# Will this change to a Trainium2 kernel pass its check?

The kernel runs 3 model parts in a row (bertl, olmo1, exaone) on the 8 cores of one Trainium2 chip. It is written with Tile and Bass and kept as a source tree under src/, which a build step joins into one file. The check builds it, runs it in the instruction-level simulator with the race detector on, and compares the outputs with a reference. The source before the change passes.

## The change

~~~diff
--- a/src/bertl/load.py
+++ b/src/bertl/load.py
@@ -10,15 +10,16 @@
     ins = inputs(cx)
     tokens = ins["x"].rearrange("(j p) d -> j p d", p=P)
     for j in range(SEGMENTS * TILES):
-        cx.stream.load(f"b_x.{j}", tokens[j])
+        cx.stream.load(f"b_x.{j}", tokens[j], short=False)
         if j == TILES - 1:
             for n in "qkv":
-                cx.stream.load(f"b_w{n}", rows(ins[f"w_{n}"], KD))
+                cx.stream.load(f"b_w{n}", rows(ins[f"w_{n}"], KD), short=False)
             columns(cx, "b_qvec16", VEC, {n: ins[n] for n in ("b_q", "b_k", "b_v")})
     columns(cx, "b_fvec16", VEC, {n: ins[n] for n in ("b_up", "g_a", "b_a")})
 def o_weights(cx):
     ins = inputs(cx)
-    cx.stream.load("b_wo", ins["w_o"].rearrange("(r p) n -> p r n", p=P))
+    blocks = ins["w_o"].rearrange("(r p) n -> r p n", p=P)
+    cx.stream.load("b_wo", *[((slice(None), r), blocks[r]) for r in range(CORES)])
     for n in ("g_a", "b_a", "g_m", "b_m"):
         cx.stream.load("b_" + n.replace("_", ""), ins[n].partition_broadcast(MINE))
 def ffn_weights(cx):
--- a/src/common/stream.py
+++ b/src/common/stream.py
@@ -22,7 +22,7 @@
             self.pace(section)
             for part in parts:
                 at, src = part if isinstance(part, tuple) else ((slice(None),), part)
-                self.cx.nc.sync.dma_start(out=t[at], in_=src, max_dma_last_dim=SHORT if self.paced and short else None).then_inc(sem, 16)
+                self.cx.nc.sync.dma_start(out=t[at], in_=src, max_dma_last_dim=SHORT if short else None).then_inc(sem, 16)
         return t
 def columns(cx, name, at, vecs):
     parts = []
--- a/src/olmo1/finish.py
+++ b/src/olmo1/finish.py
@@ -17,7 +17,7 @@
             nc.vector.tensor_tensor(y1_in(cx, j)[:OWN, at], bank[:], cx.t["o_rows"][:, j - 1, at], ALU.add)
         else:
             y1 = cx.arena.slot("o_sum")[:OWN, :]
-            (nc.vector.tensor_copy, nc.scalar.copy)[n % 2](y1, bank[:])
+            nc.scalar.copy(y1, bank[:])
             cx.ex.gather(cx.y1[:, :, at], y1, "R i n -> S R i n")
     if j:
         tile = y1_in(cx, j)
--- a/src/schedule.py
+++ b/src/schedule.py
@@ -47,8 +47,8 @@
     warm(cx, 7)
     consts.build(cx)
     b_load.first(cx)
+    b_load.o_weights(cx)
     o_load.qkv_weights(cx)
-    b_load.o_weights(cx)
     b_load.ffn_weights(cx)
     o_load.tables(cx)
     o_load.vectors(cx)
@@ -94,7 +94,7 @@
     f0, n0 = b_finish.run(cx, 0), o_entry.norm(cx, 0)
     cx.enter("d1")
     d1 = b_ffn.down(cx, 1, ("act", "act"))
-    for stage in (f0, d1, f0, n0, d1, d1, n0):
+    for stage in (f0, d1, f0, n0, d1, n0, d1):
         lead(stage, 1)
     cx.enter("qa")
     qkv0 = o_entry.qkv(cx, 0)
@@ -103,9 +103,10 @@
     o_load.gate_weights(cx, 1)
     lead(qkv0, 6)
     f1, n1 = b_finish.run(cx, 1), o_entry.norm(cx, 1)
-    lead(f1, 2)
+    lead(f1, 1)
+    drain(qkv0)
+    lead(f1, 1)
     lead(n1, 1)
-    drain(qkv0)
     cx.enter("qb")
     a0 = o_attention.run(cx, (0,))
     lead(a0, 1)
@@ -181,7 +182,7 @@
     yield from wait(2)
     for stage in (e_oproj.norm, e_ffn.gate, e_ffn.down):
         yield from stage(cx)
-    yield from wait(3)
+    yield from wait(4)
     yield from e_ffn.finish(cx)
 def wait(pieces):
     for _ in range(pieces):
~~~

## Review

The diff alters stream loads, a copy engine in finish.py and the stage order in schedule.py. In which order does src/schedule.py, up to line 80, enter sections, load weights and lead the stages?

~~~text
$ cat -n src/schedule.py | sed -n '1,80p'
1	from contextlib import ExitStack
2	from src.bertl import attention as b_attention
3	from src.bertl import ffn as b_ffn
4	from src.bertl import finish as b_finish
5	from src.bertl import load as b_load
6	from src.bertl import oproj as b_oproj
7	from src.bertl import plan as b_plan
8	from src.bertl import qkv as b_qkv
9	from src.common import act, consts, exchange, inbox
10	from src.common.context import Ctx
11	from src.common.dims import BF16, CORES, ENG
12	from src.common.matmul import warm
13	from src.common.order import drain, lead, some, weave
14	from src.exaone import attention as e_attention
15	from src.exaone import ffn as e_ffn
16	from src.exaone import keys as e_keys
17	from src.exaone import load as e_load
18	from src.exaone import oproj as e_oproj
19	from src.exaone import plan as e_plan
20	from src.exaone import qkv as e_qkv
21	from src.olmo1 import attention as o_attention
22	from src.olmo1 import entry as o_entry
23	from src.olmo1 import ffn as o_ffn
24	from src.olmo1 import finish as o_finish
25	from src.olmo1 import load as o_load
26	from src.olmo1 import norm as o_norm
27	from src.olmo1 import plan as o_plan
28	STAGES = ["start", "q0", "q1", "a1", "u0", "d0", "u1", "d1", "qa", "qb", "ab", "ga", "da", "gb0", "gb1", "gb2", "gb3", "db", "tail"]
29	RINGS = {"mm": [0, 1, 2], "up": [0, 1, 2, 5], "ln": [3, 4], "pv": [5], "sc": [3, 4], "tp": [6, 7], "l3": [5, 6, 7]}
30	IN_ORDER = {ENG.PE, ENG.Activation, ENG.DVE, ENG.Pool, ENG.SP}
31	def plan():
32	    return inbox.plan("start", "tail") + consts.plan("start", "tail") + b_plan.buffers() + o_plan.buffers() + e_plan.buffers()
33	def run(tc, ins, outs):
34	    with ExitStack() as stack:
35	        cx = Ctx(tc, ins, outs, stack, plan(), STAGES, RINGS)
36	        cx.y0 = [tc.nc.dram_tensor(f"y0_{s}", [CORES, 48, 1024], BF16) for s in range(2)]
37	        cx.y1 = tc.nc.dram_tensor("y1_0", [CORES, 16, 2048], BF16)
38	        drams = [d[:, :, :] for d in [*cx.y0, cx.y1]]
39	        stack.enter_context(exchange.opened(cx, inbox.SIZES, drams, 80))
40	        stack.enter_context(tc.manual_schedule(engines=IN_ORDER))
41	        first_layer(cx)
42	        second_layer(cx)
43	        both_last(cx)
44	def first_layer(cx):
45	    scalar, vector = cx.nc.scalar.copy, cx.nc.vector.tensor_copy
46	    act.want(cx, act.EXP)
47	    warm(cx, 7)
48	    consts.build(cx)
49	    b_load.first(cx)
50	    o_load.qkv_weights(cx)
51	    b_load.o_weights(cx)
52	    b_load.ffn_weights(cx)
53	    o_load.tables(cx)
54	    o_load.vectors(cx)
55	    cx.core = cx.nc.gpsimd.partition_id()
56	    b_load.residuals(cx, 0)
57	    b_load.residuals(cx, 1)
58	    consts.build_mine(cx)
59	    o_load.constants(cx)
60	    cx.enter("q0")
61	    qkv0 = b_qkv.run(cx, 0)
62	    lead(qkv0, 3)
63	    b_load.vectors(cx, "qvec", vector)
64	    drain(qkv0)
65	    cx.enter("q1")
66	    weave(b_attention.run(cx, 0), b_qkv.run(cx, 1))
67	    cx.enter("a1")
68	    drain(b_attention.run(cx, 1))
69	    b_load.vectors(cx, "fvec", scalar)
70	    drain(b_oproj.project(cx, 0))
71	    norm0, project1, norm1 = b_oproj.finish(cx, 0), b_oproj.project(cx, 1), b_oproj.finish(cx, 1)
72	    lead(norm0, 1)
73	    drain(o_load.turn_tables(cx))
74	    cx.enter("u0")
75	    drain(norm0, project1)
76	    lead(norm1, 1)
77	    fold = o_load.fold_qkv_weights(cx)
78	    scalar(cx.new("o_vec")[:], cx.t["o_vec16"][:])
79	    lead(fold, 2)
80	    up0 = b_ffn.up(cx, 0)
~~~

The loads and stages of the first layer were shown up to line 80; o_weights comes after qkv_weights before the change. In which order do lines 80 to 159 of src/schedule.py lead the stages?

~~~text
$ cat -n src/schedule.py | sed -n '80,159p'
80	    up0 = b_ffn.up(cx, 0)
81	    lead(up0, 2)
82	    drain(norm1)
83	    lead(up0, 2)
84	    o_load.gate_weights(cx, 0)
85	    drain(up0)
86	    cx.enter("d0")
87	    weave(b_ffn.down(cx, 0, ("dve", "act")), some(fold, 3))
88	    cx.enter("u1")
89	    up1 = b_ffn.up(cx, 1)
90	    weave(some(up1, 3), fold)
91	    drain(b_oproj.residual(cx, 0), b_oproj.residual(cx, 1), up1)
92	    act.want(cx, act.EXP)
93	def second_layer(cx):
94	    f0, n0 = b_finish.run(cx, 0), o_entry.norm(cx, 0)
95	    cx.enter("d1")
96	    d1 = b_ffn.down(cx, 1, ("act", "act"))
97	    for stage in (f0, d1, f0, n0, d1, d1, n0):
98	        lead(stage, 1)
99	    cx.enter("qa")
100	    qkv0 = o_entry.qkv(cx, 0)
101	    lead(qkv0, 1)
102	    o_load.o_weights(cx)
103	    o_load.gate_weights(cx, 1)
104	    lead(qkv0, 6)
105	    f1, n1 = b_finish.run(cx, 1), o_entry.norm(cx, 1)
106	    lead(f1, 2)
107	    lead(n1, 1)
108	    drain(qkv0)
109	    cx.enter("qb")
110	    a0 = o_attention.run(cx, (0,))
111	    lead(a0, 1)
112	    drain(n1, a0)
113	    qkv1, norm0 = o_entry.qkv(cx, 1), o_norm.run(cx, 0)
114	    lead(qkv1, 4)
115	    o_load.gate_weights(cx, 2)
116	    o_load.gate_weights(cx, 3)
117	    lead(qkv1, 2)
118	    lead(norm0, 2)
119	    drain(qkv1, norm0)
120	    cx.enter("ab")
121	    o_load.down_weights(cx, 0)
122	    a123, g0 = o_attention.run(cx, (1, 2, 3)), o_ffn.gate(cx, 0, ["ab", "ga", "ga", "ga"])
123	    lead(a123, 7)
124	    for _ in range(3):
125	        lead(g0, 1)
126	        lead(a123, 1)
127	    lead(g0, 1)
128	    cx.enter("ga")
129	    o_load.down_weights(cx, 1)
130	    e_load.past(cx, "k")
131	    lead(g0, 8)
132	    n1 = o_norm.run(cx, 1)
133	    lead(n1, 3)
134	    drain(g0, n1)
135	    e_load.vectors(cx)
136	    e_load.tables(cx)
137	    e_load.constants(cx)
138	def both_last(cx):
139	    cx.enter("da")
140	    d0, keys = o_ffn.down(cx, 0), e_keys.turn(cx)
141	    lead(d0, 2)
142	    weave(keys, d0)
143	    cx.enter("gb0")
144	    e_load.qkv_weights(cx)
145	    weave(second_group(cx), third_layer(cx))
146	    o_finish.store(cx, 3)
147	def second_group(cx):
148	    slots = ["gb0", "gb1", "gb2", "gb3"]
149	    gate = o_ffn.gate(cx, 1, slots)
150	    for s in range(4):
151	        for _ in range(4):
152	            next(gate)
153	            yield
154	        loads = {0: [lambda: e_load.past(cx, "v")], 1: [lambda: e_load.o_weights(cx)], 2: [lambda: e_load.gate_weights(cx, "gate")]}
155	        cx.enter((slots + ["db"])[s + 1])
156	        for load in loads.get(s, []):
157	            load()
158	        if s == 1:
159	            yield from o_finish.run(cx, 0)
~~~

The diff interleaves f1, n1 and qkv0 differently, all of which are built from src/bertl/finish.py and src/olmo1/entry.py. What does src/bertl/finish.py do between its yields?

~~~text
$ cat -n src/bertl/finish.py | sed -n '1,60p'
1	from src.bertl.config import EPS, HALF, MINE, TILES
2	from src.bertl.plan import part_in
3	from src.common.consts import fold_window
4	from src.common.dims import CORES, OWN
5	from src.common.matmul import accumulate_chunks, side_by_side
6	from src.common.norms import Layer
7	def run(cx, s):
8	    t = cx.t
9	    norm, banks = Layer(cx, f"b_n2.{s}"), side_by_side(cx, "ln", MINE, 2)
10	    halves = [slice(n * HALF, (n + 1) * HALF) for n in range(2)]
11	    steps = [(t["resid"][:], lambda n: t[f"b_x1.{s}"][:, halves[n]])]
12	    steps += [(fold_window(cx, j, MINE), lambda n, j=j: part_in(cx, s, j)[:, halves[n]]) for j in range(TILES)]
13	    accumulate_chunks(cx, banks, steps)
14	    for bank in banks:
15	        norm.feed(bank)
16	    yield
17	    norm.close(EPS)
18	    z, y0 = cx.new(f"b_z.{s}"), cx.new(f"b_y0.{s}")
19	    for at, bank in zip(halves, banks):
20	        norm.centre(z[:, at], bank, t["b_gm"][:, at])
21	    for at in halves:
22	        norm.scale(y0[:, at], z[:, at], t["b_bm"][:, at])
23	    yield
24	def output(cx, s):
25	    cx.ex.gather(cx.y0[s][:, :, :], cx.t[f"b_y0.{s}"][:], "R p n -> S R p n")
26	def store(cx, s):
27	    out = cx.outs[0].rearrange("(s j r i) n -> s j r i n", s=2, r=CORES, i=OWN)
28	    for j in range(TILES):
29	        cx.nc.sync.dma_start(out=out[s, j], in_=cx.y0[s][:, OWN * j : OWN * (j + 1), :])
~~~

The new order drains qkv0 before the last step of f1 and before n1. What tiles, banks and arena slots do norm and qkv in src/olmo1/entry.py use?

~~~text
$ cat -n src/olmo1/entry.py | sed -n '1,80p'
1	from src.common.dims import ALU, CORES, OWN, P
2	from src.common.matmul import accumulate, flip
3	from src.common.norms import Layer
4	from src.common.softmax import turn
5	from src.olmo1.config import E, EPS, GROUPS, HEADS, KHALF, SCALE, own, span
6	from src.olmo1.plan import ROWS, normed_in
7	def norm(cx, g):
8	    nc, x = cx.nc, cx.t[f"b_y0.{g}"]
9	    norm = Layer(cx, f"o_n1.{g}")
10	    for i in range(2):
11	        norm.feed(x[:, i * 512 : (i + 1) * 512])
12	    norm.close(EPS)
13	    n, nT = cx.new(f"o_n.{g}"), cx.new(f"o_nT.{g}")
14	    norm.norm(n[:], x[:])
15	    yield
16	    def out(bank, k0, c):
17	        nc.vector.tensor_copy(nT[:, k0 : k0 + c, :], bank[:, :, ROWS - own(g) :])
18	        cx.ex.gather(normed_in(cx, g, k0 // c), nT[:, k0 : k0 + c, :], "R p k t -> S p R k t")
19	    flip(cx, n, KHALF, ROWS, out, group=KHALF // 2)
20	    yield
21	def by_sender(ap):
22	    return ap.rearrange("p (j r i) -> p r j i", r=CORES, i=OWN)
23	def gathered(ap):
24	    return ap.rearrange("p (r j i) -> p r j i", r=CORES, i=OWN)
25	def qkv(cx, g):
26	    nc, t, at = cx.nc, cx.t, span(g)
27	    if g == 0:
28	        for n in ("o_qT", "o_kT", "o_v"):
29	            cx.new(n)
30	    width = at.stop - at.start
31	    late = []
32	    for h in range(HEADS):
33	        banks = [cx.bank("up", [P, width]) for _ in "qkv"]
34	        for half in range(2):
35	            every = normed_in(cx, g, half)
36	            for part, (n, scale) in enumerate((("o_qT", SCALE), ("o_kT", 1.0), ("o_v", 1.0))):
37	                cols = slice((part * HEADS + h) * E, (part * HEADS + h + 1) * E)
38	                pairs = [(t["o_wqkv"][:, half * KHALF // 2 + k, cols], every[:, :, k, :]) for k in range(KHALF // 2)]
39	                accumulate(cx, banks[part][:], pairs, first=half == 0, last=half == 1)
40	                if half:
41	                    raw = cx.arena.slot("o_raw")[:, :width]
42	                    nc.scalar.mul(by_sender(raw), gathered(banks[part]), scale)
43	                    late.append((n, raw, h))
44	                yield
45	                if len(late) > 1:
46	                    place(cx, g, *late.pop(0))
47	    place(cx, g, *late.pop(0))
48	    yield
49	def place(cx, g, n, raw, h):
50	    t, at = cx.t, span(g)
51	    if n == "o_v":
52	        tiles = slice(GROUPS[g][0], GROUPS[g][-1] + 1)
53	        turn(cx, raw, t[n][:, tiles, h * E : (h + 1) * E], len(GROUPS[g]), cx.nc.scalar.copy)
54	    else:
55	        rotate(cx, raw, t[n][:, h, at], at)
56	def rotate(cx, raw, dst, at):
57	    v, t = cx.nc.vector, cx.t
58	    width = at.stop - at.start
59	    turned, scaled = (cx.arena.slot(n)[:, :width] for n in ("o_turn", "o_scaled"))
60	    swapped = cx.bank("sc", [P, width])
61	    cx.nc.tensor.matmul(swapped[:], t["o_swap"][:], raw, start=True, stop=True)
62	    v.tensor_tensor(scaled, raw, t["o_cos"][:, at], ALU.mult)
63	    v.tensor_tensor(turned, swapped[:], t["o_sin"][:, at], ALU.mult)
64	    v.tensor_tensor(dst, scaled, turned, ALU.add)
~~~

Main hazard: RINGS at schedule.py line 29 puts both ln and sc on banks 3 and 4. src/bertl/finish.py holds what it takes from ln across its yield on line 16, while rotate in entry.py line 60 takes sc banks, now drained in between. Where is bank defined, and who else calls ln and sc?

~~~text
$ grep -rnE 'def bank|side_by_side|"ln"|"sc"|def slot|def flip|def enter|def new|class |def lead|def drain|"tp"' src
src/olmo1/norm.py:3:from src.common.matmul import accumulate_chunks, flip, side_by_side
src/olmo1/norm.py:15:        banks = side_by_side(cx, ("tp", "mm")[g], rows, per)
src/olmo1/attention.py:10:        live[i, h] = scores = cx.bank("sc", [P, (i + 1) * P])
src/olmo1/load.py:23:        bank = cx.bank("tp", [P, TILES, P], dtype=src.dtype)
src/olmo1/entry.py:60:    swapped = cx.bank("sc", [P, width])
src/bertl/finish.py:5:from src.common.matmul import accumulate_chunks, side_by_side
src/bertl/finish.py:9:    norm, banks = Layer(cx, f"b_n2.{s}"), side_by_side(cx, "ln", MINE, 2)
src/bertl/attention.py:14:        live[h, i] = scores = cx.bank("sc", [P, N])
src/bertl/oproj.py:4:from src.common.matmul import accumulate_chunks, flip, side_by_side
src/bertl/oproj.py:8:    cx.live["b_ln", s] = norm, banks = Layer(cx, f"b_n1.{s}"), side_by_side(cx, "mm", MINE, 2)
src/schedule.py:29:RINGS = {"mm": [0, 1, 2], "up": [0, 1, 2, 5], "ln": [3, 4], "pv": [5], "sc": [3, 4], "tp": [6, 7], "l3": [5, 6, 7]}
src/common/arena.py:8:class Buf:
src/common/arena.py:43:class Arena:
src/common/arena.py:53:    def enter(self, stage):
src/common/arena.py:60:    def new(self, name):
src/common/arena.py:63:    def slot(self, name):
src/common/arena.py:68:    def bank(self, role, shape, dtype=F32):
src/common/pipe.py:2:class Pipe:
src/common/stream.py:7:class Stream:
src/common/order.py:1:def drain(*stages):
src/common/order.py:9:def lead(stage, pieces):
src/common/matmul.py:7:def side_by_side(cx, role, rows, chunks):
src/common/matmul.py:24:def flip(cx, src, blocks, tokens, evacuate, group=8):
src/common/matmul.py:29:        bank = cx.bank("tp", [P, per, tokens], dtype=BF16)
src/common/exchange.py:3:class Exchange:
src/common/context.py:4:class Tiles(dict):
src/common/context.py:11:class Ctx:
src/common/context.py:19:    def new(self, name):
src/common/context.py:22:    def bank(self, role, shape, **kw):
src/common/context.py:24:    def enter(self, stage):
src/common/softmax.py:11:    bank = cx.bank("tp", [P, blocks, P], dtype=BF16)
src/common/norms.py:9:class Layer:
src/exaone/attention.py:9:    banks = [cx.bank("sc", [P, B, HALF, G]) for _ in range(2)]
src/exaone/keys.py:7:        bank = cx.bank("tp", [P, 2 * per, P], dtype=BF16)
src/build.py:43:class Module:
src/build.py:112:            self.edit(n.lineno, line.index(n.name.encode(), line.index(b"class " if isinstance(n, ast.ClassDef) else b"def ", n.col_offset) + 4), n.name, self.prefix + n.name)
~~~

How does src/common/arena.py choose a bank, and what ends the old tenant there?

~~~text
$ cat -n src/common/arena.py | sed -n '1,80p'
1	from dataclasses import dataclass
2	from src.common.dims import BF16, F32, P
3	SBUF_BYTES = 212480
4	BANK_BYTES = 2048
5	ALIGN = 64
6	POWERS = (0.25, 0.5, 0.75, 1, 1.25, 1.5, 2, 3)
7	@dataclass
8	class Buf:
9	    name: str
10	    free: tuple
11	    dtype: object
12	    first: str
13	    last: str
14	    parts: int = P
15	    offset: int = -1
16	    @property
17	    def nbytes(self):
18	        n = 4 if self.dtype == F32 else 2
19	        for d in self.free:
20	            n *= d
21	        return -(-n // ALIGN) * ALIGN
22	def pack(bufs, stages):
23	    at = {s: i for i, s in enumerate(stages)}
24	    life = lambda b: at[b.last] - at[b.first] + 1
25	    tries = [fit(sorted(bufs, key=lambda b: -(b.nbytes**p) * life(b) ** q), at) for p in POWERS for q in (0, *POWERS)]
26	    top, offsets = min(tries, key=lambda x: x[0])
27	    for b in bufs:
28	        b.offset = offsets[b.name]
29	    return top
30	def fit(order, at):
31	    placed, offsets = [], {}
32	    for b in order:
33	        lo, hi = at[b.first], at[b.last]
34	        assert lo <= hi, b.name
35	        pos = 0
36	        for start, end in sorted((s, e) for s, e, first, last in placed if first <= hi and lo <= last):
37	            if pos + b.nbytes <= start:
38	                break
39	            pos = max(pos, end)
40	        offsets[b.name] = pos
41	        placed.append((pos, pos + b.nbytes, lo, hi))
42	    return max(end for _, end, _, _ in placed), offsets
43	class Arena:
44	    def __init__(self, tc, stack, bufs, stages, rings):
45	        self.plan = {b.name: b for b in bufs}
46	        assert len(self.plan) == len(bufs), "two buffers of one name"
47	        used = pack(bufs, stages)
48	        assert used <= SBUF_BYTES, f"the plan needs {used} bytes a partition"
49	        self.sbuf = stack.enter_context(tc.sbuf_pool(name="arena", bufs=1))
50	        self.psum = stack.enter_context(tc.psum_pool(name="banks", bufs=1))
51	        self.rings, self.turn, self.count = rings, dict.fromkeys(rings, 0), 0
52	        self.stages, self.stage = stages, 0
53	    def enter(self, stage):
54	        assert self.stages.index(stage) >= self.stage, stage
55	        self.stage = self.stages.index(stage)
56	    def alive(self, name):
57	        b = self.plan[name]
58	        assert self.stages.index(b.first) <= self.stage <= self.stages.index(b.last), (name, self.stages[self.stage])
59	        return b
60	    def new(self, name):
61	        b = self.alive(name)
62	        return self.sbuf.tile([b.parts, *b.free], b.dtype, offset=b.offset, name=name)
63	    def slot(self, name):
64	        turn = self.turn.setdefault(name, 0)
65	        self.turn[name] += 1
66	        count = sum(n.rpartition(".")[0] == name for n in self.plan)
67	        return self.new(f"{name}.{turn % count}")
68	    def bank(self, role, shape, dtype=F32):
69	        ring = self.rings[role]
70	        at = ring[self.turn[role] % len(ring)]
71	        self.turn[role] += 1
72	        self.count += 1
73	        size = 4 if dtype == F32 else 2
74	        for d in shape[1:]:
75	            size *= d
76	        assert size <= BANK_BYTES, shape
77	        return self.psum.tile(shape, dtype, offset=at * BANK_BYTES, name=f"{role}{self.count}")
78	def ring(make, name, slots, *rest):
79	    return [make(f"{name}.{i}", *rest) for i in range(slots)]
80	def bf(name, free, first, last, parts=P):
~~~

Layer is defined in src/common/norms.py, and finish.py lines 14 to 22 call feed before the yield and close, centre and scale after it. Which of these read the ln bank in PSUM, and on which engine?

~~~text
$ cat -n src/common/norms.py | sed -n '1,60p'
1	from src.common.act import activation
2	from src.common.arena import f32
3	from src.common.dims import ACT, ALU
4	def plan(name, rows, chunks, first, last):
5	    return [f32(f"{name}_bn", (chunks, 6), first, last, rows), f32(f"{name}_st", (5,), first, last, rows)]
6	def inverse_root(cx, out, var):
7	    activation(cx, out, var, ACT.Ln)
8	    activation(cx, out, out, ACT.Exp, scale=-0.5)
9	class Layer:
10	    def __init__(self, cx, name):
11	        self.cx, self.bn, self.st, self.fed = cx, cx.new(f"{name}_bn"), cx.new(f"{name}_st"), 0
12	    def feed(self, chunk):
13	        self.cx.nc.vector.bn_stats(self.bn[:, self.fed, :], chunk)
14	        self.fed += 1
15	    def close(self, eps):
16	        v, st = self.cx.nc.vector, self.st
17	        v.bn_aggr(st[:, 0:2], self.bn[:])
18	        v.tensor_scalar(st[:, 2:3], st[:, 1:2], eps, None, ALU.add)
19	        inverse_root(self.cx, st[:, 3:4], st[:, 2:3])
20	    def centre(self, out, chunk, gain):
21	        self.cx.nc.vector.scalar_tensor_tensor(out, chunk, self.st[:, 0:1], gain, ALU.subtract, ALU.mult)
22	    def scale(self, out, chunk, bias):
23	        self.cx.nc.vector.scalar_tensor_tensor(out, chunk, self.st[:, 3:4], bias, ALU.mult, ALU.add)
24	    def norm(self, out, chunk):
25	        self.cx.nc.vector.tensor_scalar(out, chunk, self.st[:, 0:1], self.st[:, 3:4], ALU.subtract, ALU.mult)
26	    def shift(self):
27	        v, st = self.cx.nc.vector, self.st
28	        v.scalar_tensor_tensor(st[:, 4:5], st[:, 0:1], -1.0, st[:, 3:4], ALU.mult, ALU.mult)
29	    def norm_act(self, out, chunk):
30	        self.cx.nc.scalar.activation(out, chunk, ACT.Identity, bias=self.st[:, 4:5], scale=self.st[:, 3:4])
~~~

The new loop leads n0 before the last d1 piece, so the count of d1 pieces matters. What does src/bertl/ffn.py do between its yields in down?

~~~text
$ cat -n src/bertl/ffn.py | sed -n '1,60p'
1	from src.bertl.config import HALF, KD, KF, N, PARTS, TILES
2	from src.bertl.plan import VEC, part_in, x1_in
3	from src.common.act import GELU, activation, want
4	from src.common.dims import ACT, CORES, OWN, P
5	from src.common.matmul import accumulate
6	def up(cx, s):
7	    t, hid = cx.t, cx.new(f"b_hid.{s}")
8	    w = t["b_wup"].rearrange("p k (m f) -> p k f m", f=KF)
9	    banks = [cx.bank("up", [P, N]) for _ in range(KF)]
10	    per = KD // PARTS
11	    for part in range(PARTS):
12	        x1 = x1_in(cx, s, part)
13	        for f, bank in enumerate(banks):
14	            pairs = [(w[:, part * per + k, f, :], x1[:, :, k, :]) for k in range(per)]
15	            if part < PARTS - 1:
16	                accumulate(cx, bank[:], pairs, first=part == 0, last=False)
17	            else:
18	                gelu(cx, bank, pairs, t[f"in_s{s}"], hid, f)
19	                yield
20	        if part < PARTS - 1:
21	            yield
22	def gelu(cx, bank, pairs, inbox, hid, f):
23	    t = cx.t
24	    bias = t["b_fvec"][:, VEC["b_up"] + f : VEC["b_up"] + f + 1]
25	    by_owner = hid[:, f, :].rearrange("p (j r i) -> p r j i", r=CORES, i=OWN)
26	    turned = lambda b: b.rearrange("p (r j i) -> p r j i", r=CORES, i=OWN)
27	    want(cx, GELU)
28	    evacuate = lambda b: activation(cx, by_owner, turned(b), ACT.Gelu_apprx_tanh, bias=bias)
29	    cx.pipe.run("up", "act", bank, pairs, evacuate, [t["b_wup"], inbox], [hid, t["b_fvec"]], first=False)
30	def down(cx, s, engines):
31	    t = cx.t
32	    for j in range(TILES):
33	        for n in range(2):
34	            part = cx.arena.slot("b_part")
35	            at = slice(n * HALF, (n + 1) * HALF)
36	            pairs = [(t[f"b_hid.{s}"][:, f, j * P : (j + 1) * P], t["b_wdown"][:, f, at]) for f in range(KF)]
37	            used = [t[f"b_hid.{s}"], t["b_wdown"]]
38	            cx.pipe.copy("down", engines[n], cx.bank("mm", [P, HALF]), pairs, part[:], used, part)
39	            cx.ex.scatter(part_in(cx, s, j)[:, at], part[:], "R (S i) n -> S (R i) n")
40	        yield
~~~

Arena.bank in arena.py lines 68 to 77 takes the next bank of the role's ring by turn with an offset and never ends the old tenant. What are HEADS and the other sizes that set how many sc banks qkv0 takes?

~~~text
$ grep -rnE '^(HEADS|MINE|TILES|GROUPS|E|KHALF|SEGMENTS|OWN|CORES|B|HALF|N|KD|KF|PARTS|P|H|HEADS, .*|.*HEADS.*|.*MINE.*) ?=|def own|def span' src
src/olmo1/config.py:3:TILES = T // P
src/olmo1/config.py:4:GROUPS = ((0,), (1, 2, 3))
src/olmo1/config.py:5:HEADS = 2
src/olmo1/config.py:6:E = 128
src/olmo1/config.py:9:KD = D // P
src/olmo1/config.py:10:KHALF = KD // 2
src/olmo1/config.py:11:HALF = D // 2
src/olmo1/config.py:12:KF = F // CORES // P
src/olmo1/config.py:19:def own(g):
src/olmo1/config.py:21:def span(g):
src/bertl/config.py:3:SEGMENTS = 2
src/bertl/config.py:4:N = T // SEGMENTS
src/bertl/config.py:5:TILES = N // P
src/bertl/config.py:6:MINE = TILES * OWN
src/bertl/config.py:7:E = 64
src/bertl/config.py:10:KD = D // P
src/bertl/config.py:11:KF = F // CORES // P
src/bertl/config.py:12:HALF = D // 2
src/bertl/config.py:13:PARTS = 4
src/bertl/plan.py:42:    return cx.t["in_d"][:, s * CORES * MINE : (s + 1) * CORES * MINE].rearrange("p (r t) -> p r t", r=CORES)
src/bertl/finish.py:12:    steps += [(fold_window(cx, j, MINE), lambda n, j=j: part_in(cx, s, j)[:, halves[n]]) for j in range(TILES)]
src/bertl/oproj.py:33:    flip(cx, normed, KD, MINE, out, group=KD // PARTS)
src/common/dims.py:2:P = 128
src/common/dims.py:3:CORES = 8
src/common/dims.py:11:OWN = P // CORES
src/exaone/config.py:6:KD = D // P
src/exaone/config.py:7:KF = F // CORES // P
src/exaone/config.py:9:HEADS = G + 1
src/exaone/attention.py:5:HALF = CHUNKS // 2
src/exaone/qkv.py:25:    heads = qkv[:, : HEADS * E].rearrange("b (h e) -> b h e", e=E)
~~~

What do the documents say about tiles placed at an offset and the release of their earlier tenant?

~~~text
$ grep -rnE '[Rr]eleas|stale|overwritten|offset=|reuse|[Dd]eadlock' docs
(library or docs, not printed)
~~~

HEADS is 2 as printed. The docs grep pointed to programming-models/02-tile.md lines 29 to 56 on offsets. What do those lines say when an earlier tile is read after a later one at the same bytes is written?

~~~text
$ cat -n docs/trainium-docs/programming-models/02-tile.md | sed -n '26,100p'
(library or docs, not printed)
~~~

The page says that the first write of a tile placed with offset= is held back for the last use of tiles written before it on its bytes. A cycle needs rotate to come first on the Vector queue, and assumes that instructions of one engine keep program order under manual_schedule, opened in schedule.py line 40 with IN_ORDER. What does the Tile page say of that order and of a wait that stands ahead of what it waits for?

~~~text
$ grep -rnE 'manual_schedule|Deadlock detected|program order' docs/trainium-docs/programming-models/02-tile.md
(library or docs, not printed)
~~~

Line 184 of 02-tile.md keeps listed engines in written order, and line 206 says a slot freed only by a later instruction of the same engine stops the compile. Does the run stop on the bank cycle between f1 and rotate?

## Verdict

1. The change drains qkv0 between the two pieces of f1. Before, lead(f1, 2) finished f1 before the drain.
2. finish.py line 9 takes its bank for f1 from ln, which turns over banks 3 and 4. Vector reads it again in centre (norms.py line 21), after the yield at finish.py line 16.
3. qkv yields 13 times for HEADS 2; seven pieces are led, and the drain still places q and k of head 1. Each rotate takes an sc bank (entry.py line 60) from the same ring 3, 4, so two consecutive turns meet the bank of f1.
4. A first write at an offset waits for the last use of the earlier tile there. The rotate matmul therefore waits for centre of f1. Vector, in IN_ORDER, has rotate's line 63, which reads that matmul, ahead of centre. PE waits for Vector and Vector for PE: a cycle.
5. In the d1 swap, n0 uses tp and down uses mm, on separate banks. The Scalar copy keeps its o_sum slot and bank.
6. Open: the limits of max_dma_last_dim were not read; refusal there is less likely than the cycle.

Forecast: deadlock.

## The check

~~~text
tile_stack_bertl_olmo1_exaone.py: 41 modules, 1578 lines
E   concourse.bass_interp.DeadlockException: Deadlock detected!
E   Tile sc86_1345 (needed by I-1346, InstMatmult from src/olmo1/entry.py:61) is waiting for a slot of tag 'offset=8192 bytes=2048 bufs=1 align_bytes=32' of pool 'banks' (bufs=1); all of that tag's slots are held by ln83_1296.
E   If the tiles on a line above must be live at the same time, raise bufs= for their tag or give some of them another tag.
E   If tiles on the same bytes must be live at the same time, give one of them other bytes, for example with offset= or a larger ring window.
Core 0 deadlocked waiting for tile slot sc86_1345 (space=PSUM, bytes=262144, tag=Some("offset=8192 bytes=2048 bufs=1 align_bytes=32_banks_98")) in I-1346
(cores stuck: [0]; every core's waits and its program are in check.log)
1 failed
~~~

## Finding the cause

The message: sc86_1345 at offset 8192, bank 4, waits for ln83_1296 in I-1346 from entry.py line 61. How do the f1, n1 and qkv0 lines stand in the changed src/schedule.py?

~~~text
$ grep -rnE 'f1|n1|qkv0|wait\(|f0|d1' src/schedule.py
28:STAGES = ["start", "q0", "q1", "a1", "u0", "d0", "u1", "d1", "qa", "qb", "ab", "ga", "da", "gb0", "gb1", "gb2", "gb3", "db", "tail"]
61:    qkv0 = b_qkv.run(cx, 0)
62:    lead(qkv0, 3)
64:    drain(qkv0)
94:    f0, n0 = b_finish.run(cx, 0), o_entry.norm(cx, 0)
95:    cx.enter("d1")
96:    d1 = b_ffn.down(cx, 1, ("act", "act"))
97:    for stage in (f0, d1, f0, n0, d1, n0, d1):
100:    qkv0 = o_entry.qkv(cx, 0)
101:    lead(qkv0, 1)
104:    lead(qkv0, 6)
105:    f1, n1 = b_finish.run(cx, 1), o_entry.norm(cx, 1)
106:    lead(f1, 1)
107:    drain(qkv0)
108:    lead(f1, 1)
109:    lead(n1, 1)
113:    drain(n1, a0)
133:    n1 = o_norm.run(cx, 1)
134:    lead(n1, 3)
135:    drain(g0, n1)
179:    yield from wait(5)
182:    yield from wait(2)
185:    yield from wait(4)
187:def wait(pieces):
~~~

Which other lines of check.log name ln83_1296 or the instructions that still use it?

~~~text
$ grep -rnE 'ln83|sc86|finish.py' check.log
4517:Core 0, ins I-2933, InstTensorCopy from src/olmo1/finish.py:20 deadlocked waiting for instruction I-2931, InstMatmult from src/common/matmul.py:5 to complete in instruction I-2933
4518:Core 0, ins I-2933, InstTensorCopy from src/olmo1/finish.py:20 deadlocked waiting for instruction I-2912, InstActivation from src/common/act.py:10 to start in instruction I-2933
4519:Core 0, ins I-2933, InstTensorCopy from src/olmo1/finish.py:20 deadlocked waiting for instruction I-6954, InstRemoteWaitInc from src/common/pipe.py:9 to start in instruction I-2933
4520:Core 0, ins I-2933, InstTensorCopy from src/olmo1/finish.py:20 deadlocked waiting for instruction I-1557, InstTensorScalarPtr from src/common/norms.py:25 to start in instruction I-2933
4521:Core 0, ins I-2934, InstRemoteDMABroadcastHostgenTriggerAnt from src/common/exchange.py:8 deadlocked waiting for instruction I-2933, InstTensorCopy from src/olmo1/finish.py:20 to complete in instruction I-2934
4528:Core 0, ins I-2939, InstTensorCopy from src/olmo1/finish.py:20 deadlocked waiting for instruction I-2937, InstMatmult from src/common/matmul.py:5 to complete in instruction I-2939
4529:Core 0, ins I-2939, InstTensorCopy from src/olmo1/finish.py:20 deadlocked waiting for instruction I-6965, InstRemoteWaitInc from src/common/pipe.py:9 to start in instruction I-2939
4530:Core 0, ins I-2939, InstTensorCopy from src/olmo1/finish.py:20 deadlocked waiting for instruction I-1557, InstTensorScalarPtr from src/common/norms.py:25 to start in instruction I-2939
4531:Core 0, ins I-2939, InstTensorCopy from src/olmo1/finish.py:20 deadlocked waiting for instruction I-2933, InstTensorCopy from src/olmo1/finish.py:20 to start in instruction I-2939
4533:Core 0, ins I-2940, InstRemoteDMABroadcastHostgenTriggerAnt from src/common/exchange.py:8 deadlocked waiting for instruction I-2939, InstTensorCopy from src/olmo1/finish.py:20 to complete in instruction I-2940
4540:Core 0, ins I-2945, InstTensorCopy from src/olmo1/finish.py:20 deadlocked waiting for instruction I-2943, InstMatmult from src/common/matmul.py:5 to complete in instruction I-2945
4541:Core 0, ins I-2945, InstTensorCopy from src/olmo1/finish.py:20 deadlocked waiting for instruction I-2939, InstTensorCopy from src/olmo1/finish.py:20 to start in instruction I-2945
4542:Core 0, ins I-2945, InstTensorCopy from src/olmo1/finish.py:20 deadlocked waiting for instruction I-6977, InstRemoteWaitInc from src/common/pipe.py:9 to start in instruction I-2945
4543:Core 0, ins I-2945, InstTensorCopy from src/olmo1/finish.py:20 deadlocked waiting for instruction I-1631, InstTensorTensor from src/olmo1/norm.py:29 to start in instruction I-2945
4544:Core 0, ins I-2945, InstTensorCopy from src/olmo1/finish.py:20 deadlocked waiting for instruction I-6622, InstRemoteWaitInc from src/common/pipe.py:9 to start in instruction I-2945
[cut]
~~~

Moving the drain leaves the gather of n0 ahead of the last d1 scatter, as in the change. Where are the inboxes in_n, in_d, in_s0 and in_s1 named across src?

~~~text
$ grep -rnE 'in_n|in_d|in_s0|in_s1|in_s\{' src
src/olmo1/plan.py:52:    tile = cx.t[("in_n", "in_s0")[g]]
src/olmo1/plan.py:55:    return [cx.t[n] for n in (("in_n",), ("in_s0", "in_s1"))[g]]
src/olmo1/plan.py:62:    return cx.t[("in_s0", "in_s1", "in_n")[j - 1]][:, :D]
src/olmo1/ffn.py:39:            cx.ex.gather(cx.t["in_d"][:, cols], part[:OWN, :], "R i n -> S (R i) n")
src/bertl/plan.py:42:    return cx.t["in_d"][:, s * CORES * MINE : (s + 1) * CORES * MINE].rearrange("p (r t) -> p r t", r=CORES)
src/bertl/plan.py:45:    return cx.t[f"in_s{s}"][:, part * n : (part + 1) * n].rearrange("p (r k t) -> p r k t", r=CORES, k=KD // PARTS)
src/bertl/ffn.py:18:                gelu(cx, bank, pairs, t[f"in_s{s}"], hid, f)
src/common/inbox.py:2:SIZES = {"in_n": 2048, "in_s0": 3072, "in_s1": 3072, "in_b": 8192, "in_d": 2048}
src/exaone/plan.py:66:    return cx.t["in_n" if i == 1 else "in_d"][:]
~~~

cx.ex.gather and cx.ex.scatter are issued in an order that the change alters for n0 and d1. How does src/common/exchange.py pick semaphores?

~~~text
$ cat -n src/common/exchange.py | sed -n '1,70p'
1	from contextlib import contextmanager
2	from src.common.dims import GROUP
3	class Exchange:
4	    def __init__(self, cc):
5	        self.cc, self.free = cc, list(cc.sems)
6	    def _send(self, out, in_, **how):
7	        sem = self.free.pop(0)
8	        inc = self.cc.remote_dma_broadcast_einops(out, in_, remote_sem=sem, **how)
9	        self.cc.wait_inc(sem, inc, acquire=[out])
10	    def gather(self, out, in_, pattern):
11	        self._send(out, in_, repeat=pattern)
12	    def scatter(self, out, in_, pattern):
13	        self._send(out, in_, rearrange=pattern)
14	@contextmanager
15	def opened(cx, inboxes, drams, sems):
16	    outs = [cx.new(n)[:] for n in inboxes] + drams
17	    with cx.tc.collective(replica_groups=GROUP, shared_outs=outs, sems=sems) as cc:
18	        cx.ex = Exchange(cc)
19	        yield
~~~

The exchange takes a fresh semaphore per send (exchange.py line 7), and the printed check.log lines name neither ln83 nor sc86. The output itself names them. Does finishing both pieces of f1 before drain(qkv0) remove the stop, and does anything else then fail?

The message names sc86_1345 for the matmul I-1346 (entry.py line 61), waiting for offset 8192, bank 4, which ln83_1296 holds. In the changed src/schedule.py, line 106 leads one piece of f1, so finish.py line 9 takes the ln bank and the piece ends at the yield on line 16, before centre reads the bank. Line 107 then drains qkv0, whose remaining rotates take sc banks 3 and 4. The second needs bank 4. Its Vector reads are written ahead of the centre calls of f1, which come with line 108, and Vector keeps written order. The bank is freed by an instruction standing behind the one that needs it. The change split lead(f1, 2) around the drain and so set this off.

~~~diff
--- a/src/schedule.py
+++ b/src/schedule.py
@@ -103,9 +103,8 @@
     o_load.gate_weights(cx, 1)
     lead(qkv0, 6)
     f1, n1 = b_finish.run(cx, 1), o_entry.norm(cx, 1)
-    lead(f1, 1)
+    lead(f1, 2)
     drain(qkv0)
-    lead(f1, 1)
     lead(n1, 1)
     cx.enter("qb")
     a0 = o_attention.run(cx, (0,))
~~~

The build will likely order all tiles, since f1 reads its ln bank before any rotate of the drain writes bank 4, and qkv0 still ends ahead of n1. The run likely passes; what remains less sure is the new DMA splitting, whose limits were not read.

~~~text
tile_stack_bertl_olmo1_exaone.py: 41 modules, 1577 lines
Relative error of output 0 in the simulator: 4.131e-03
Relative error of output 1 in the simulator: 7.411e-03
Relative error of output 2 in the simulator: 1.084e-02
1 passed
~~~

The fix was run again with one part left out at a time (lines of the changed kernel):
- src/schedule.py:106: needed; without it: E   KeyError: 'b_y0.1'
- src/schedule.py:108: not needed, the check passes without it.

What is left of the fix, which passes:

~~~diff
--- a/src/schedule.py
+++ b/src/schedule.py
@@ -103,7 +103,7 @@
     o_load.gate_weights(cx, 1)
     lead(qkv0, 6)
     f1, n1 = b_finish.run(cx, 1), o_entry.norm(cx, 1)
-    lead(f1, 1)
+    lead(f1, 2)
     drain(qkv0)
     lead(f1, 1)
     lead(n1, 1)
~~~

## Why

The build stopped in Tile's scheduler: sc86_1345, needed by the rotate matmul at src/olmo1/entry.py line 61, waited for the PSUM slot at offset 8192, bank 4, held by ln83_1296. RINGS gives ln and sc the same banks, 3 and 4. The change led one piece of f1, which ends at the yield in src/bertl/finish.py line 16, before centre reads the ln bank, and then drained qkv0. On Vector, listed in IN_ORDER, rotate's read of its sc bank (line 63) was thus written ahead of those centre calls. Leading both pieces of f1 first, with the rest of the change kept, passed; this isolates the order of the pieces. To carry away: in this kernel, draining qkv0's rotates between f1's two pieces failed, while finishing both pieces before that drain held.

Read before the verdict: src/schedule.py:1-80, src/schedule.py:80-159, src/bertl/finish.py:1-60, src/olmo1/entry.py:1-80, src/common/arena.py:1-80, src/common/norms.py:1-60, src/bertl/ffn.py:1-60, docs/trainium-docs/programming-models/02-tile.md:26-100.
